# Will this change to a Trainium2 kernel pass its check?

The kernel runs 3 model parts in a row (jina, sd15, granite350) on the 8 cores of one Trainium2 chip. It is written with Tile and Bass and kept as a source tree under src/, which a build step joins into one file. The check builds it, runs it in the instruction-level simulator with the race detector on, and compares the outputs with a reference. The source before the change passes.

## The change

~~~diff
--- a/src/schedule.py
+++ b/src/schedule.py
@@ -70,131 +70,136 @@
     s_load.cross(k, None)
     j_qkv.project(k)
     j_attend.biases(k)
+    j_mixer.own_rows(k)
     g_load.past_keys(k, 0, None)
-def _units(k):
-    u = j_attend.units(k.jina.crit, 0) + j_attend.units(k.jina.rest, 3)
-    steps = (j_attend.scores, j_attend.weigh, j_attend.invert, j_attend.turn, j_attend.mix)
-    return [lambda i, *bank, f=f: f(k, u[i], *bank) for f in steps]
-def _keys(k, keys, n, bank, at=0):
+def _keys(k, n, *banks):
+    for i in range(n):
+        k.keys.send(banks[i % len(banks)])
+def _drip(k, n):
     for _ in range(n):
-        keys.send((bank, at))
-def _drip(drip, n):
-    for _ in range(n):
-        next(drip, None)
+        next(k.drip, None)
+def _attention(k):
+    crit, rest = k.jina.crit, k.jina.rest
+    u = j_attend.units(crit, 0) + j_attend.units(rest, 3)
+    pair = (k.ps.P0, k.ps.P1)
+    j_attend.scores(k, u[0], pair[0])
+    for n in range(11):
+        if n < 8:
+            j_attend.scores(k, u[n + 1], pair[(n + 1) % 2])
+        if n < 9:
+            j_attend.weigh(k, u[n], pair[n % 2])
+        if 1 <= n < 10:
+            j_attend.invert(k, u[n - 1])
+            j_attend.turn(k, u[n - 1])
+        if n >= 2:
+            j_attend.mix(k, u[n - 2])
+        if n == 4:
+            exchange.scatter(k, crit.mix_in[:], crit.mix[:])
 def _jina(k):
     t, ps = k.jina, k.ps
-    crit = t.crit
-    s, x, r, b, c = _units(k)
+    crit, rest = t.crit, t.rest
     k.keys = g_keys.drip(k)
     next(k.keys)
-    turn = lambda n: lambda: _keys(k, k.keys, n, ps.P1, 512)
-    s(0, ps.P0), s(1, ps.P1), x(0, ps.P0), x(1, ps.P1), s(2, ps.P0), r(0), r(1), b(0), x(2, ps.P0)
-    c(0), b(1), r(2), c(1), b(2), c(2)
-    exchange.scatter(k, crit.mix_in[:], crit.mix[:])
-    j_mixer.own_rows(k)
-    s_memory.make(k)
-    s(3, ps.P0), x(3, ps.P0)
+    _attention(k)
     j_mixer.project(k, crit)
     _norm(k, j_mixer.job(k, crit, "a"), lambda: warm(k, ps.P1, 3, 512), lambda: warm(k, ps.P1, 2, 512))
     exchange.gather(k, crit.all[:], crit.x1_b[:].rearrange(FLAT))
-    exchange.gather(k, k.sd15.cross[:], k.sd15.pack[:], "side")
+    exchange.scatter(k, rest.mix_in[:], rest.mix[:], "side")
     ffn.table(k, ffn.TANH)
     j_mixer.add_bias(k, crit)
-    r(3), b(3), s(4, ps.P0), x(4, ps.P0), c(3), turn(6)(), s(5, ps.P0), x(5, ps.P0)
+    s_memory.make(k)
+    warm(k, ps.P0, 5)
     s_load.feed(k, crit.all)
     g_load.past_keys(k, 1, None)
-    banks = (ps.P1[:, 0:512], 0), (ps.P1[:, 512:1024], 1), (ps.b6[:], 2)
-    ffn.whole(k, j_mixer.net(k, crit), (ps.P1, ps.b6), banks)
+    banks = (ps.b7[:], 0), (ps.P1[:, 0:512], 0), (ps.P1[:, 512:1024], 1)
+    ffn.whole(k, j_mixer.net(k, crit), (ps.P1, ps.b6, ps.b7), banks)
     ffn.table(k, ffn.LOGS)
     exchange.scatter(k, crit.sums[:], crit.all[:])
-    r(4), r(5), b(4), s(6, ps.P0), x(6, ps.P0), c(4), b(5), c(5)
-    vectors.make(k, 1, ps.b6)
+    exchange.gather(k, k.sd15.cross[:], k.sd15.pack[:], "side")
+    j_mixer.project(k, rest)
+    norm.center(k, j_mixer.job(k, rest, "a"))
+    vectors.make(k, 1, ps.b4)
+    g_load.weights(k, "q", crit.sums)
     j_mixer.total(k, crit)
-    _norm(k, j_mixer.job(k, crit, "m"), turn(2), turn(1))
+    _norm(k, j_mixer.job(k, crit, "m"), lambda: warm(k, ps.P1, 3, 512), lambda: None)
 def _sd15(k):
     t, ps, rest, crit = k.sd15, k.ps, k.jina.rest, k.jina.crit
     every, sums = t.all[:, :, 0:160], t.sums[:, :, 0:160]
-    s, x, r, b, c = _units(k)
-    turn = lambda n: lambda: _keys(k, k.keys, n, ps.P1, 512)
-    _norm(k, s_own.first_job(k, crit.y_t), turn(2), turn(1))
+    turn = lambda n: lambda: _keys(k, n, (ps.P0, 0), (ps.b4, 0), (ps.b5, 0))
+    drip = lambda n: lambda: _drip(k, n)
+    _norm(k, s_own.first_job(k, crit.y_t), lambda: warm(k, ps.P1, 3, 512), lambda: None)
     exchange.gather(k, every, t.h[:].rearrange(FLAT))
-    r(6), b(6), s(7, ps.P0), x(7, ps.P0), c(6), s(8, ps.P0), x(8, ps.P0), r(7), b(7), c(7)
+    norm.finish(k, j_mixer.job(k, rest, "a"))
+    exchange.gather(k, rest.all[:], rest.x1_b[:].rearrange(FLAT), "side")
     s_own.residual(k, crit.y_t)
+    rows_out.turn(k, crit.y_t, crit.y, 6, 32, ps.P0)
+    turn(3)()
     s_own.scores(k)
-    r(8), b(8), c(8)
-    g_load.weights(k, "q", t.qk)
+    g_load.weights(k, "kv", t.qk)
+    turn(3)()
     s_own.values(k)
     exchange.scatter(k, sums, every)
-    exchange.scatter(k, rest.mix_in[:], rest.mix[:], "side")
-    rows_out.turn(k, crit.y_t, crit.y, 6, 32, ps.P0)
-    j_mixer.project(k, rest)
-    norm.center(k, j_mixer.job(k, rest, "a"))
-    g_load.weights(k, "kvo", t.sums)
+    k.drip = ffn.drip(k, j_mixer.net(k, rest))
+    ffn.table(k, ffn.TANH)
+    drip(8)()
+    ffn.table(k, ffn.LOGS)
+    g_load.weights(k, "o", t.sums)
     s_cross.total(k)
-    norm.center(k, s_cross.job(k, "c"))
-    norm.finish(k, j_mixer.job(k, rest, "a"))
-    norm.finish(k, s_cross.job(k, "c"))
-    exchange.gather(k, rest.all[:], rest.x1_b[:].rearrange(FLAT), "side")
+    _norm(k, s_cross.job(k, "c"), drip(3), lambda: None)
     s_cross.add_bias(k, "sd15_b_co")
     s_cross.scores(k)
     ffn.table(k, ffn.TANH)
-    _keys(k, k.keys, 2, ps.P0)
+    drip(4)()
     s_cross.values(k)
     ffn.table(k, ffn.LOGS)
     s_cross.project(k)
     g_keys.rotation(k)
-    k.drip = ffn.drip(k, j_mixer.net(k, rest))
-    drip = lambda n: lambda: _drip(k.drip, n)
-    _norm(k, s_cross.job(k, "m"), drip(3), drip(3))
+    _norm(k, s_cross.job(k, "m"), drip(3), lambda: None)
     exchange.gather(k, every, t.h[:].rearrange(FLAT))
     rows_out.send(k, "j_crit", crit.y, 32, 768, k.outs[0][0:256, :])
     ffn.table(k, ffn.TANH)
     s_cross.add_bias(k, "sd15_b_down")
     j_mixer.add_bias(k, rest)
-    drip(7)()
+    drip(8)()
     g_load.past_values(k, 0, 3, t.all)
     ffn.whole(k, s_feed.net(k), (ps.P1, ps.b6, ps.b7), ((ps.b7[:], 0), (ps.P1[:, 0:512], 0), (ps.P1[:, 512:1024], 1)))
     exchange.scatter(k, sums, every)
-    drip(12)()
+    drip(10)()
+    ffn.table(k, ffn.LOGS)
     g_load.past_values(k, 3, 4, t.sums)
     g_load.weights(k, ("gate", "up", "down"), None)
     s_feed.total(k)
 def _granite(k):
     t, ps, rest, crit = k.granite, k.ps, k.jina.rest, k.jina.crit
     every, sums = t.all[:, :, 0:128], t.sums[:, :, 0:128]
-    drip = lambda n: _drip(k.drip, n)
     g_project.start(k, k.sd15.y_t)
-    drip(6)
-    ffn.table(k, ffn.LOGS)
+    _keys(k, 4, (ps.P0, 0), (ps.b7, 0))
     norm.rms(k, g_project.job(k, "a"))
-    _keys(k, k.keys, 2, ps.P0)
+    _keys(k, 2, (ps.P0, 0), (ps.b7, 0))
     g_project.project(k)
-    drip(6)
-    ffn.table(k, ffn.TANH)
+    _keys(k, 4, (ps.P0, 0), (ps.b7, 0))
+    _drip(k, 4)
     g_attend.scores(k)
-    drip(5)
+    _drip(k, 5)
     g_attend.weights(k)
-    drip(3)
+    _drip(k, 60)
+    exchange.scatter(k, rest.sums[:], rest.all[:], "side")
     g_attend.values(k)
     rows_out.turn(k, k.sd15.y_t, k.sd15.y, 5, 32, ps.P0)
-    ffn.table(k, ffn.LOGS)
-    drip(3)
     g_feed.out_project(k)
     norm.rms(k, g_project.job(k, "m"))
     exchange.gather(k, every, t.h[:].rearrange(FLAT))
-    drip(60)
-    exchange.scatter(k, rest.sums[:], rest.all[:], "side")
     rows_out.send(k, "s", k.sd15.y, 32, 640, k.outs[1][:, :])
     ffn.table(k, ffn.TANH)
+    j_mixer.total(k, rest)
+    norm.center(k, j_mixer.job(k, rest, "m"))
     ffn.whole(k, g_feed.net(k), (ps.P1, ps.b6, ps.b7), ((ps.b6[:], 0), (ps.b7[:], 0)))
     exchange.scatter(k, sums, every)
     ffn.table(k, ffn.LOGS)
-    warm(k, ps.P1, 5)
+    norm.finish(k, j_mixer.job(k, rest, "m"))
+    rows_out.turn(k, rest.y_t, rest.y, 6, 64, ps.P0)
     g_feed.total(k)
     rows_out.turn(k, t.y_t, t.y, 8, 16, ps.P1)
     rows_out.send(k, "g", t.y, 16, 1024, k.outs[2][:, :], parity=False, stream=None)
-    j_mixer.total(k, rest)
-    norm.layer(k, j_mixer.job(k, rest, "m"))
-    rows_out.turn(k, rest.y_t, rest.y, 6, 64, ps.P0)
     rows_out.send(k, "j_rest", rest.y, 64, 768, k.outs[0][256:768, :])
 
~~~

## Review

The diff reorders src/schedule.py: the rest attention moves ahead, k.drip is created earlier, s_memory.make and the rest exchanges move, and the key steps, on P1 and P0 before, go to P0, b4, b5 and b7. The first question is what surrounds these hunks before the change: which helpers and loads stand in src/schedule.py, and in which order?

~~~text
$ cat -n src/schedule.py | sed -n '1,80p'
1	from src.common import consts, exchange, ffn, norm, rows_out, vectors
2	from src.common.ctx import Ctx
3	from src.common.warm import warm
4	from src.granite import attend as g_attend
5	from src.granite import config as granite
6	from src.granite import feed as g_feed
7	from src.granite import keys as g_keys
8	from src.granite import load as g_load
9	from src.granite import plan as g_plan
10	from src.granite import project as g_project
11	from src.jina import attend as j_attend
12	from src.jina import config as jina
13	from src.jina import load as j_load
14	from src.jina import mixer as j_mixer
15	from src.jina import plan as j_plan
16	from src.jina import qkv as j_qkv
17	from src.sd15 import config as sd15
18	from src.sd15 import cross as s_cross
19	from src.sd15 import feed as s_feed
20	from src.sd15 import load as s_load
21	from src.sd15 import memory as s_memory
22	from src.sd15 import own as s_own
23	from src.sd15 import plan as s_plan
24	FLAT = "p m r -> p (m r)"
25	def run(tc, ins, outs):
26	    k = Ctx(tc, ins, outs)
27	    k.const = consts.place(k.arena)
28	    k.jina = j_plan.place(k.arena)
29	    k.sd15 = s_plan.place(k.arena, k.jina)
30	    k.granite = g_plan.place(k.arena, k.jina)
31	    k.vec_rows = vectors.table(jina.VECTORS, sd15.VECTORS + granite.VECTORS)
32	    with tc.manual_schedule():
33	        _begin(k)
34	        _jina(k)
35	        _sd15(k)
36	        _granite(k)
37	def _norm(k, job, gap, rest):
38	    norm.center(k, job)
39	    gap()
40	    norm.finish(k, job)
41	    rest()
42	def _begin(k):
43	    name = lambda layer: [n for n, _ in layer]
44	    t, ps = k.jina, k.ps
45	    j_load.keys(k)
46	    consts.make(k)
47	    k.dve.memset(k.sd15.wcq[:, :, 640:688], 0.0)
48	    k.dve.memset(t.wo_c[64:128], 0.0)
49	    for p in (t.crit, t.rest):
50	        k.dve.memset(p.mix[:], 0.0)
51	    k.pid = k.sp.partition_id()
52	    k.parity = k.sp.snap(k.pid & 1)
53	    j_load.positions(k)
54	    consts.load_own(k)
55	    j_load.others(k)
56	    vectors.load(k, name(jina.VECTORS)[:3], "act")
57	    ffn.table(k, ffn.LOGS)
58	    warm(k, ps.b7, 10)
59	    vectors.load(k, name(jina.VECTORS)[3:], "sp")
60	    j_qkv.turn(k)
61	    j_qkv.keys(k)
62	    consts.spread_own(k, ps.b6)
63	    j_attend.gaps(k)
64	    vectors.make(k, 0, ps.b7)
65	    j_load.own(k)
66	    s_load.memory(k)
67	    s_load.own(k, None)
68	    vectors.load(k, name(sd15.VECTORS + granite.VECTORS), "sp")
69	    g_keys.shift_table(k)
70	    s_load.cross(k, None)
71	    j_qkv.project(k)
72	    j_attend.biases(k)
73	    g_load.past_keys(k, 0, None)
74	def _units(k):
75	    u = j_attend.units(k.jina.crit, 0) + j_attend.units(k.jina.rest, 3)
76	    steps = (j_attend.scores, j_attend.weigh, j_attend.invert, j_attend.turn, j_attend.mix)
77	    return [lambda i, *bank, f=f: f(k, u[i], *bank) for f in steps]
78	def _keys(k, keys, n, bank, at=0):
79	    for _ in range(n):
80	        keys.send((bank, at))
~~~

Lines 37-80 show _norm as center, gap, finish, rest, and keys.send of a pair of bank and column, as in the new _keys. The diff passes crit.sums, t.qk and t.sums to g_load.weights where it earlier passed t.qk and t.sums. Where does that last argument go, and into which tiles do the loads go?

~~~text
$ cat -n src/granite/load.py | sed -n '1,70p'
1	from src.granite.config import PAIRS
2	TILED = "(t p) c -> p t c"
3	STEP = PAIRS // 4
4	def _past(k, name, parts):
5	    src = k.ins[f"granite350_{name}_past"][:, :, :, :].rearrange("b h (p a) e -> p (b h) (a e)", a=2)
6	    return [(part, part[:], src[:, STEP * i : STEP * i + STEP, :]) for i, part in enumerate(parts)]
7	def _weight(k, w, name):
8	    return w, w[:], k.ins[f"granite350_w_{name}"][:, :].rearrange(TILED, p=128)
9	def past_keys(k, half, after):
10	    k.stream.load("g_load_keys", _past(k, "k", k.granite.past)[2 * half : 2 * half + 2], after=after)
11	def past_values(k, first, last, after):
12	    k.stream.load("g_load_values", _past(k, "v", k.granite.values)[first:last], after=after)
13	def weights(k, names, after):
14	    t = k.granite
15	    tensors = {"q": t.wq, "k": t.wk, "v": t.wv, "o": t.wo, "gate": t.w_gate, "up": t.w_up, "down": t.w_down}
16	    k.stream.load("g_load_w", [_weight(k, tensors[x], x) for x in names], after=after)
~~~

The diff passes new banks to ffn.whole and creates ffn.drip earlier in _sd15, with counts of 8, 3, 4, 3, 8, 10, 4, 5 and 60. What does each step of ffn.drip issue, on which banks, and what does ffn.whole do with its bank lists?

~~~text
$ cat -n src/common/ffn.py | sed -n '40,118p'
40	def _silu(k, s, net, m, gate, up, at):
41	    w, n = net.widths[m], net.n
42	    g, _, u = (v[0:w, 0:n] for v in net.tmp[m % len(net.tmp)])
43	    k.act.wait_ge(s.PE, at)
44	    a = s.act(k.act.activation(out=u, in_=gate[0:w], func=ACT.Tanh, scale=0.5))
45	    k.dve.wait_ge(s.ACT, a)
46	    d = s.dve(k.dve.scalar_tensor_tensor(out=g, in0=u, scalar=1.0, in1=gate[0:w], op0=ALU.add, op1=ALU.mult))
47	    k.dve.wait_ge(s.DVE, d)
48	    return s.dve(k.dve.tensor_tensor(out=net.hid[m][0:w, 0:n], in0=g, in1=up[0:w], op=ALU.mult))
49	def whole(k, net, tensors, acc):
50	    ps, n, units = k.ps, net.n, len(net.widths)
51	    banks = (ps.P1[:, 0:512], ps.P1[:, 512:1024], ps.b6[:])
52	    with Section(k, "ffn", *used(k, net, range(units)), net.down, *tensors) as s:
53	        at = []
54	        for m in range(units):
55	            gate, up = banks[m][:, 0:n], banks[m][:, n : 2 * n]
56	            _acc(k, net, net.gate, m, gate)
57	            p = s.pe(_acc(k, net, net.up, m, up))
58	            at.append(_silu(k, s, net, m, gate, up, p) if net.act == "silu" else _up(k, s, net, m, up, p, *_gate(k, s, net, m, gate, p)))
59	        per, done = 512 // n, [0] * len(acc)
60	        for h in range(units):
61	            k.pe.wait_ge(s.DVE, at[h])
62	            for i, (bank, free) in enumerate(acc):
63	                if free > h:
64	                    continue
65	                tiles = range(per * i, min(per * i + per, net.tiles))
66	                for unit in range(done[i], h + 1):
67	                    last = _sums(k, net, unit, tiles, bank)
68	                done[i] = h + 1
69	                if h == units - 1:
70	                    _leave(k, s, net, tiles, bank, s.pe(last), i % 2 == 0)
71	def _sums(k, net, unit, tiles, bank):
72	    n, w = net.n, net.widths[unit]
73	    for i, m in enumerate(tiles):
74	        last = k.pe.matmul(
75	            bank[:, n * i : n * i + n], lhsT=net.down[0:w, unit, 128 * m : 128 * m + 128], rhs=net.hid[unit][0:w, 0:n],
76	            start=unit == 0 and i == 0, stop=unit == len(net.widths) - 1, skip_group_check=True,
77	        )
78	    return last
79	def _leave(k, s, net, tiles, bank, at, on_act):
80	    src = bank[:, 0 : net.n * len(tiles)].rearrange("p (m r i) -> p m r i", m=len(tiles), r=8)
81	    dst = net.out[:, tiles[0] : tiles[-1] + 1]
82	    if at:
83	        (k.act if on_act else k.dve).wait_ge(s.PE, at)
84	    if on_act:
85	        return s.act(k.act.mul(dst, src, 0.5))
86	    return s.dve(k.dve.tensor_scalar(out=dst, in0=src, scalar1=0.5, scalar2=None, op0=ALU.mult))
87	def drip(k, net):
88	    ps = k.ps
89	    for m in range(len(net.widths)):
90	        for weights, bank in ((net.gate, ps.b4), (net.up, ps.b5)):
91	            lo, w = sum(net.widths[:m]), net.widths[m]
92	            for f in range(net.tiles):
93	                with Section(k, "ffn_drip", net.every, weights, bank) as s:
94	                    s.pe(k.pe.matmul(bank[0:w], lhsT=weights[:, f, lo : lo + w], rhs=net.x(f), start=f == 0, stop=f == net.tiles - 1, skip_group_check=True))
95	                yield
96	        _drip_gate(k, net, m)
97	        _drip_up(k, net, m)
98	    for m in range(net.tiles):
99	        bank = (ps.b4, ps.b5)[m % 2]
100	        for unit in range(len(net.widths)):
101	            with Section(k, "ffn_drip", net.hid[unit], net.down, bank) as s:
102	                s.pe(_sums(k, net, unit, (m,), bank[:]))
103	            yield
104	        with Section(k, "ffn_leave", net.every, bank) as s:
105	            _leave(k, s, net, (m,), bank[:], None, m % 2 == 0)
106	def _drip_gate(k, net, m):
107	    g, q, u = net.tmp[m % len(net.tmp)]
108	    with Section(k, "ffn_gate", g, q, u, vectors.tile_of(k, f"{net.name}_b_gate"), k.ps.b4) as s:
109	        _gate(k, s, net, m, k.ps.b4[:], None)
110	def _drip_up(k, net, m):
111	    with Section(k, "ffn_up", *net.tmp[m % len(net.tmp)], net.hid[m], vectors.tile_of(k, f"{net.name}_b_up"), k.ps.b5) as s:
112	        _up(k, s, net, m, k.ps.b5[:], None, None, None)
113	def total(k, parts, out):
114	    return mm.acc(k, out, ((k.const.eye[:], parts[:, r, :]) for r in range(8)))
~~~

src/granite/load.py lines 13-16 pass after to k.stream.load; src/common/ffn.py lines 87-112 hold b4 and b5 open over several yields, so a foreign write to a bank with an open sum would break that sum. The diff also swaps the side exchanges: rest.mix_in now goes before sd15.cross. Which semaphore and buffers does exchange use for one exchange?

~~~text
$ cat -n src/common/exchange.py | sed -n '1,80p'
1	GROUP = [list(range(8))]
2	def _send(k, out, mine, stream, **pattern):
3	    with k.tc.collective(replica_groups=GROUP, shared_outs=[out], sems=1, stream=stream) as cc:
4	        (recv,) = cc.sems
5	        inc = cc.remote_dma_broadcast_einops(out, mine, remote_sem=recv, **pattern)
6	        cc.wait_inc(recv, inc, acquire=[out])
7	def gather(k, out, mine, stream=None):
8	    _send(k, out, mine, stream, repeat="R p f -> S p R f")
9	def gather_rows(k, out, mine, stream=None):
10	    _send(k, out, mine, stream, repeat="R p f -> S R p f")
11	def scatter(k, out, mine, stream=None):
12	    _send(k, out, mine, stream, rearrange="R p S f -> S p R f")
~~~

The open question from src/common/ffn.py lines 87-112 is who else uses b4, b5, b6, b7, P0 and P1, since the drip keeps b4 and b5 partly filled and the keys now go to P0, b4, b5 and b7. Which lines of src/ name these banks, and where are Section and the stream defined?

~~~text
$ grep -rnE 'ps\.(b[4-7]|P[01])|class (Section|Stream|Ctx)|ps = ' src
src/schedule.py:44:    t, ps = k.jina, k.ps
src/schedule.py:58:    warm(k, ps.b7, 10)
src/schedule.py:62:    consts.spread_own(k, ps.b6)
src/schedule.py:64:    vectors.make(k, 0, ps.b7)
src/schedule.py:76:    steps = (j_attend.scores, j_attend.weigh, j_attend.invert, j_attend.turn, j_attend.mix)
src/schedule.py:85:    t, ps = k.jina, k.ps
src/schedule.py:90:    turn = lambda n: lambda: _keys(k, k.keys, n, ps.P1, 512)
src/schedule.py:91:    s(0, ps.P0), s(1, ps.P1), x(0, ps.P0), x(1, ps.P1), s(2, ps.P0), r(0), r(1), b(0), x(2, ps.P0)
src/schedule.py:96:    s(3, ps.P0), x(3, ps.P0)
src/schedule.py:98:    _norm(k, j_mixer.job(k, crit, "a"), lambda: warm(k, ps.P1, 3, 512), lambda: warm(k, ps.P1, 2, 512))
src/schedule.py:103:    r(3), b(3), s(4, ps.P0), x(4, ps.P0), c(3), turn(6)(), s(5, ps.P0), x(5, ps.P0)
src/schedule.py:106:    banks = (ps.P1[:, 0:512], 0), (ps.P1[:, 512:1024], 1), (ps.b6[:], 2)
src/schedule.py:107:    ffn.whole(k, j_mixer.net(k, crit), (ps.P1, ps.b6), banks)
src/schedule.py:110:    r(4), r(5), b(4), s(6, ps.P0), x(6, ps.P0), c(4), b(5), c(5)
src/schedule.py:111:    vectors.make(k, 1, ps.b6)
src/schedule.py:118:    turn = lambda n: lambda: _keys(k, k.keys, n, ps.P1, 512)
src/schedule.py:121:    r(6), b(6), s(7, ps.P0), x(7, ps.P0), c(6), s(8, ps.P0), x(8, ps.P0), r(7), b(7), c(7)
src/schedule.py:129:    rows_out.turn(k, crit.y_t, crit.y, 6, 32, ps.P0)
src/schedule.py:141:    _keys(k, k.keys, 2, ps.P0)
src/schedule.py:156:    ffn.whole(k, s_feed.net(k), (ps.P1, ps.b6, ps.b7), ((ps.b7[:], 0), (ps.P1[:, 0:512], 0), (ps.P1[:, 512:1024], 1)))
src/schedule.py:170:    _keys(k, k.keys, 2, ps.P0)
src/schedule.py:179:    rows_out.turn(k, k.sd15.y_t, k.sd15.y, 5, 32, ps.P0)
src/schedule.py:189:    ffn.whole(k, g_feed.net(k), (ps.P1, ps.b6, ps.b7), ((ps.b6[:], 0), (ps.b7[:], 0)))
src/schedule.py:192:    warm(k, ps.P1, 5)
src/schedule.py:194:    rows_out.turn(k, t.y_t, t.y, 8, 16, ps.P1)
src/schedule.py:198:    rows_out.turn(k, rest.y_t, rest.y, 6, 64, ps.P0)
src/common/section.py:1:class Section:
src/common/ctx.py:3:class Ctx:
src/common/ctx.py:10:        self.ps = self.arena.ps
src/common/arena.py:41:        self.ps = SimpleNamespace()
src/common/stream.py:1:class Stream:
src/common/consts.py:14:    c.eps = {e: r.place(f"eps{e}", [128, 1], F32) for e in (1e-05, 1e-06)}
src/common/ffn.py:51:    banks = (ps.P1[:, 0:512], ps.P1[:, 512:1024], ps.b6[:])
src/common/ffn.py:88:    ps = k.ps
src/common/ffn.py:90:        for weights, bank in ((net.gate, ps.b4), (net.up, ps.b5)):
src/common/ffn.py:99:        bank = (ps.b4, ps.b5)[m % 2]
src/common/ffn.py:108:    with Section(k, "ffn_gate", g, q, u, vectors.tile_of(k, f"{net.name}_b_gate"), k.ps.b4) as s:
src/common/ffn.py:109:        _gate(k, s, net, m, k.ps.b4[:], None)
src/common/ffn.py:111:    with Section(k, "ffn_up", *net.tmp[m % len(net.tmp)], net.hid[m], vectors.tile_of(k, f"{net.name}_b_up"), k.ps.b5) as s:
src/common/ffn.py:112:        _up(k, s, net, m, k.ps.b5[:], None, None, None)
(99 lines in all)
~~~

The list showed 40 of 99 lines, so it did not show the other users of b4 and b5; it showed that src/common/ffn.py lines 88-112 use both. The diff adds vectors.make on b4. Which lines of src/ name b4 or b5, and does any run between the steps of the drip that the diff starts in _sd15?

~~~text
$ grep -rnE '\bb[45]\b' src
src/common/ffn.py:90:        for weights, bank in ((net.gate, ps.b4), (net.up, ps.b5)):
src/common/ffn.py:99:        bank = (ps.b4, ps.b5)[m % 2]
src/common/ffn.py:108:    with Section(k, "ffn_gate", g, q, u, vectors.tile_of(k, f"{net.name}_b_gate"), k.ps.b4) as s:
src/common/ffn.py:109:        _gate(k, s, net, m, k.ps.b4[:], None)
src/common/ffn.py:111:    with Section(k, "ffn_up", *net.tmp[m % len(net.tmp)], net.hid[m], vectors.tile_of(k, f"{net.name}_b_up"), k.ps.b5) as s:
src/common/ffn.py:112:        _up(k, s, net, m, k.ps.b5[:], None, None, None)
src/jina/mixer.py:8:    return (k.ps.P1, k.ps.b6) if p.part.first == 0 else (k.ps.P0, k.ps.b5)
src/jina/attend.py:52:    t, b, b4, b5, pt, diag = k.jina, u.b, k.ps.b4, k.ps.b5, k.jina.pt[u.d], k.jina.diag[u.d]
src/jina/attend.py:56:            last = mm.turn(k, b4[:, at(j)], t.p[b][:, at(j)], diag[:])
src/jina/attend.py:59:        a = s.act(k.act.copy(out=pt[:, 0:512], in_=b4[:]))
src/jina/attend.py:61:            last = mm.turn(k, b5[:, at(j)], t.p[b][:, at(4 + j)], diag[:])
src/jina/attend.py:65:        d = s.dve(k.dve.tensor_copy(out=pt[:, 512:768], in_=b5[:, 0:256]))
src/jina/attend.py:66:        s.out(s.ACT, a, b4)
src/jina/attend.py:67:        s.out(s.DVE, d, b5)
src/jina/attend.py:70:    bank = k.ps.b5 if u.c == 2 else k.ps.b7
src/jina/qkv.py:15:    used = (t.x_t, t.wq, t.wk, t.wv, t.k_ab, t.k_c, t.q_ab, t.q_c, t.v, k.const.vec[0], ps.P0, ps.P1, ps.b4, ps.b5, ps.b6, ps.b7)
src/jina/qkv.py:40:    n = s.pe(_features(k, ps.b4, t.wq, 0, 128, 384))
src/jina/qkv.py:42:    q = s.dve(k.dve.tensor_scalar(out=t.q_ab[:], in0=ps.b4[:, 0:384], scalar1=col("jina_b_q", 0, 128), scalar2=0.125, op0=ALU.add, op1=ALU.mult))
src/jina/qkv.py:46:    n = s.pe(_features(k, ps.b5, t.wq, 128, 192, 384))
src/jina/qkv.py:48:    s.dve(k.dve.tensor_scalar(out=t.q_c[:], in0=ps.b5[0:64, 0:384], scalar1=col("jina_b_q", 1, 64), scalar2=0.125, op0=ALU.add, op1=ALU.mult))
src/jina/qkv.py:49:    for i, bank in enumerate((ps.b6, ps.b7, ps.b4)):
src/jina/qkv.py:50:        if bank is ps.b4:
src/sd15/memory.py:5:    t, eye, wide, b4 = k.sd15, k.const.eye, k.ps.P0, k.ps.b4
src/sd15/memory.py:6:    with Section(k, "s_memory", t.mem, t.mem_t, t.wck, t.wcv, t.pack, eye, wide, b4) as s:
src/sd15/memory.py:14:        keys, values = b4[0:WIDTH, 0:MEM], b4[:, MEM : MEM + WIDTH]
~~~

The class grep pointed to src/common/ctx.py, src/common/section.py, src/common/arena.py and src/common/stream.py. The SBUF side is open: rest.all, rest.mix, k.granite.wq and k.granite.past may share bytes with tiles whose life the diff moves. Which regions does the placing of the granite tiles give? Line 30 of src/schedule.py names g_plan.place with k.jina.

~~~text
$ cat -n src/granite/plan.py | sed -n '1,70p'
1	from types import SimpleNamespace
2	from src.common.arena import F32
3	from src.granite.config import B, D, HEADS, KV, PAIRS, TILES
4	def place(arena, jina):
5	    t = SimpleNamespace(all=jina.crit.all, sums=jina.crit.sums, big=jina.crit.big, hid=jina.crit.hid)
6	    t.wq = arena.region("granite_wq").place("g_wq", [128, TILES, D])
7	    w = arena.region("granite_wkv")
8	    t.wk, t.wv = (w.place(f"g_w{x}", [128, TILES, 256]) for x in "kv")
9	    f = arena.region("granite_feed")
10	    t.w_gate, t.w_up = (f.place(f"g_w_{x}", [128, TILES, 256]) for x in ("gate", "up"))
11	    t.w_down = f.place("g_w_down", [128, 2, D])
12	    past, keys, values = (arena.region(f"granite_{x}") for x in ("past", "keys", "values"))
13	    cut = lambda r, x: [r.place(f"g_{x}{i}", [128, PAIRS // 4, 128]) for i in range(4)]
14	    t.past = cut(past, "past")
15	    t.keys = cut(keys, "keys")
16	    t.values = cut(values, "values")
17	    t.wo = arena.region("granite_wo").place("g_wo", [128, TILES, D])
18	    r = arena.region("granite_rotation")
19	    t.rot, t.shift = r.place("g_rot", [128, 128]), r.place("g_shift", [128, 128], F32)
20	    t.q2 = r.place("g_q2", [128, 2, B, HEADS])
21	    _rows(t, arena.region("granite_rows"))
22	    return t
23	def _rows(t, r):
24	    t.x, t.w = (r.place(f"g_{x}", [128, TILES, B], F32) for x in "xw")
25	    t.q, t.h, t.mix, t.y_t = (r.place(f"g_{x}", [128, TILES, B]) for x in ("q", "h", "mix", "y_t"))
26	    t.r = r.place("g_r", [128, 2, B], F32)
27	    t.qkv = r.place("g_qkv", [128, 12, B])
28	    t.k_new, t.v_new = (r.place(f"g_{x}_new", [64, B, KV], F32) for x in "kv")
29	    t.prod = r.place("g_prod", [64, B * HEADS])
30	    t.st, t.pt = r.place("g_st", [128, 512]), r.place("g_pt", [128, 2, B, HEADS])
31	    t.diag = [r.place(f"g_diag{i}", [128, 128]) for i in range(2)]
32	    t.low, t.high = r.place("g_low", [128, 2], F32), r.place("g_high", [128, 2])
33	    t.p_new, t.inv, t.add, t.odd = (r.place(f"g_{x}", [64, B * HEADS], F32) for x in ("p_new", "inv", "add", "odd"))
34	    t.y = r.place("g_y", [B, D])
~~~

Bank users of b4 and b5 outside src/common/ffn.py are src/jina/mixer.py line 8, src/jina/attend.py, src/jina/qkv.py and src/sd15/memory.py. src/granite/plan.py puts past, keys and values in named regions. The diff leaves ten key steps until after past_values is issued. Do values, past or the granite weight regions share bytes, and how does src/common/arena.py (named by the class grep) place them?

~~~text
$ cat -n src/common/arena.py | sed -n '1,75p'
1	from types import SimpleNamespace
2	from concourse import mybir
3	F32, BF16 = mybir.dt.float32, mybir.dt.bfloat16
4	SIZE = 212768
5	BANK = 512
6	KB = 1024
7	MAP = {
8	    "const": (0, 6),
9	    "jina_weights": (6, 27),
10	    "granite_feed": (6, 12),
11	    "jina_rows": (33, 60),
12	    "jina_attn": (93, 66),
13	    "sd15_rows": (93, 6.25),
14	    "granite_past": (99.25, 16),
15	    "granite_wq": (119, 16),
16	    "granite_wo": (135, 16),
17	    "granite_wkv": (151, 8),
18	    "sd15_weights": (159, 31),
19	    "granite_values": (159, 16),
20	    "granite_rows": (176, 13),
21	    "granite_rotation": (206, 1.75),
22	    "granite_keys": (190, 16),
23	    "sd15_memory": (190, 6),
24	}
25	class Region:
26	    def __init__(self, arena, start, size):
27	        self.arena, self.start, self.size, self.used = arena, start, size, 0
28	    def place(self, name, shape, dtype=BF16):
29	        nbytes = 4 if dtype == F32 else 2
30	        for n in shape[1:]:
31	            nbytes *= n
32	        at = self.used
33	        self.used = -(-(at + nbytes) // 32) * 32
34	        assert self.used <= self.size, f"{name}: {self.used} bytes, the region has {self.size}"
35	        return self.arena.nc.alloc_sbuf_tensor_at(name, list(shape), dtype, offset=self.arena.base + self.start + at)
36	class Arena:
37	    def __init__(self, nc):
38	        self.nc = nc
39	        self.base = -(-nc.sbuf_base // 32) * 32
40	        nc.alloc_sbuf_tensor("arena", [128, SIZE], mybir.dt.uint8)
41	        self.ps = SimpleNamespace()
42	        for i in range(2):
43	            setattr(self.ps, f"P{i}", nc.alloc_psum_tensor(f"P{i}", [128, 2 * BANK], F32))
44	        for i in range(4, 8):
45	            setattr(self.ps, f"b{i}", nc.alloc_psum_tensor(f"b{i}", [128, BANK], F32))
46	        self.consts = self.region("const")
47	    def region(self, name, skip=0):
48	        start, size = (int(n * KB) for n in MAP[name])
49	        assert start + size <= SIZE, name
50	        return Region(self, start + skip, size - skip)
~~~

src/common/arena.py lines 7-24 put granite_feed (6, 12) over jina_weights, sd15_rows, granite_past and granite_wq over jina_attn (93, 66), and granite_values over sd15_weights; granite_past and granite_keys do not meet granite_values. Which tiles of jina lie under granite_feed, granite_past and granite_wq, and are the scratch, hid and pt tiles of rest shared or doubled? Line 28 of src/schedule.py names j_plan.place.

~~~text
$ cat -n src/jina/plan.py | sed -n '1,75p'
1	from types import SimpleNamespace
2	from src.common.arena import F32
3	from src.jina.config import CRIT, D, HIDDEN, REST, TILES
4	def place(arena):
5	    t = SimpleNamespace(crit=SimpleNamespace(part=CRIT), rest=SimpleNamespace(part=REST))
6	    _attention(t, arena.region("jina_attn"))
7	    w = arena.region("jina_weights")
8	    t.wo_ab, t.wo_c = (w.place(f"j_wo_{x}", [128, 4, D]) for x in ("ab", "c"))
9	    t.w_gate, t.w_up = (w.place(f"j_w_{x}", [128, TILES, HIDDEN]) for x in ("gate", "up"))
10	    t.w_down = w.place("j_w_down", [128, HIDDEN // 128, D])
11	    r = arena.region("jina_rows")
12	    for p in (t.crit, t.rest):
13	        _rows(p, r)
14	        _feed(p, r)
15	    t.xo = r.place("j_xo", [96, D])
16	    t.xo_t = r.place("j_xo_t", [128, TILES, 96], F32)
17	    t.y_s = r.place("s_y", [32, 640])
18	    return t
19	def _attention(t, r):
20	    t.x = [r.place(f"j_x{i}", [128, D]) for i in range(6)]
21	    t.x_t = r.place("j_x_t", [128, TILES, D])
22	    t.wq, t.wk, t.wv = (r.place(f"j_w{x}", [128, TILES, 192]) for x in "qkv")
23	    at = r.used
24	    t.gap = r.place("j_gap", [128, 2, 640], F32)
25	    after, r.used = r.used, at
26	    third = r.place("j_s2", [128, D], F32), r.place("j_p2", [128, D])
27	    r.used = after
28	    t.slope = r.place("j_slope", [128, 3], F32)
29	    t.bias = [r.place(f"j_bias{c}", [128, 2, 640], F32) for c in range(3)]
30	    t.k_ab, t.k_c = r.place("j_k_ab", [128, D]), r.place("j_k_c", [64, D])
31	    t.q_ab, t.q_c = r.place("j_q_ab", [128, 384]), r.place("j_q_c", [64, 384])
32	    t.v = r.place("j_v", [128, 6, 192])
33	    t.s = [*(r.place(f"j_s{i}", [128, D], F32) for i in range(2)), third[0]]
34	    t.p = [*(r.place(f"j_p{i}", [128, D]) for i in range(2)), third[1]]
35	    t.pt = [r.place(f"j_pt{i}", [128, D]) for i in range(2)]
36	    t.diag = [r.place(f"j_diag{i}", [128, 128]) for i in range(2)]
37	    t.low, t.sum, t.inv = ([r.place(f"j_{x}{i}", [128, 1], F32) for i in range(3)] for x in ("low", "sum", "inv"))
38	def _rows(p, r):
39	    n, rows = p.part.name, p.part.rows
40	    p.mix = r.place(f"j_mix_{n}", [128, 8, rows])
41	    p.mix_in = r.place(f"j_mix_in_{n}", [128, 8, rows])
42	    p.x1 = r.place(f"j_x1_{n}", [128, TILES, rows], F32)
43	    p.x1_b = r.place(f"j_x1_b_{n}", [128, TILES, rows])
44	    p.all = r.place(f"j_all_{n}", [128, 8, TILES * rows])
45	    p.sums = r.place(f"j_sums_{n}", [128, 8, TILES * rows])
46	    p.y_t = r.place(f"j_y_t_{n}", [128, TILES, rows])
47	    p.y = r.place(f"j_y_{n}", [rows, D])
48	    p.z, p.c, p.w = (r.place(f"j_{x}_{n}", [128, TILES, rows], F32) for x in "zcw")
49	    p.z_b, p.q = (r.place(f"j_{x}_{n}", [128, TILES, rows]) for x in ("z_b", "q"))
50	    p.r = r.place(f"j_r_{n}", [128, 2, rows], F32)
51	def _feed(p, r):
52	    n, rows = p.part.name, p.part.count
53	    p.scratch = r.used
54	    p.big = [[r.place(f"j_f{i}{j}_{n}", [128, rows], F32) for i in range(3)] for j in range(2 if rows == 256 else 1)]
55	    p.hid = [r.place(f"j_hid{m}_{n}", [128, rows]) for m in range(3)]
~~~

The diff runs a rolling order with turn of unit n-1 ahead of mix of unit n-2, which the old order did not do. src/jina/attend.py lines 52-70 name b4, b5, b7 and index pt and diag by u.d and p by u.b. How are u.b and u.d cycled, and does any step write into a buffer that an earlier unit still needs?

~~~text
$ cat -n src/jina/attend.py | sed -n '1,80p'
1	from types import SimpleNamespace
2	from concourse import mybir
3	from src.common import mm, vectors
4	from src.common.section import Section
5	ACT, ALU = mybir.ActivationFunctionType, mybir.AluOpType
6	def gaps(k):
7	    t = k.jina
8	    with Section(k, "j_gaps", t.gap, k.const.sign) as s:
9	        n = s.pool(k.pool.iota(t.gap[:], [[0, 2], [2, 640]], base=-512, channel_multiplier=-2, allow_small_or_imprecise_dtypes=True))
10	        k.act.wait_ge(s.POOL, n)
11	        s.act(k.act.activation(out=t.gap[:, 0, :], in_=t.gap[:, 0, :], func=ACT.Abs))
12	        s.act(k.act.activation(out=t.gap[:, 1, :], in_=t.gap[:, 1, :], func=ACT.Abs, bias=k.const.sign[:]))
13	def biases(k):
14	    t = k.jina
15	    with Section(k, "j_bias", t.gap, t.slope, *t.bias) as s:
16	        for c in range(3):
17	            s.dve(k.dve.tensor_scalar(out=t.bias[c][:], in0=t.gap[:], scalar1=t.slope[:, c : c + 1], scalar2=None, op0=ALU.mult))
18	def window(slot):
19	    return slice(256 - 128 * slot, 640 - 128 * slot)
20	def units(p, first):
21	    return [
22	        SimpleNamespace(p=p, i=i, slot=slot, c=c, b=(first + 3 * i + c) % 3, d=(first + 3 * i + c) % 2)
23	        for i, slot in enumerate(p.part.slots) for c in range(3)
24	    ]
25	def scores(k, u, bank):
26	    t = k.jina
27	    rows = slice(64, 128) if u.c == 1 else slice(0, 64)
28	    q, key = (t.q_c, t.k_c) if u.c == 2 else (t.q_ab, t.k_ab)
29	    with Section(k, "j_scores", q, key, bank) as s:
30	        for lo, hi in ((0, 512), (512, 768)):
31	            last = k.pe.matmul(bank[:, lo:hi], lhsT=q[rows, 128 * u.slot : 128 * u.slot + 128], rhs=key[rows, lo:hi], start=True, stop=True)
32	        s.pe(last)
33	def weigh(k, u, bank):
34	    t, b = k.jina, u.b
35	    both = lambda ap: ap.rearrange("p (a j) -> p a j", a=2)
36	    with Section(k, "j_weigh", t.bias[u.c], t.s[b], t.low[b]) as s:
37	        d = s.dve(k.dve.tensor_tensor_reduce(
38	            out=both(t.s[b][:]), in0=both(bank[:, 0:768]), in1=t.bias[u.c][:, :, window(u.slot)],
39	            scale=-1.0, scalar=3.0e38, op0=ALU.add, op1=ALU.min, accum_out=t.low[b][:],
40	        ))
41	        s.out(s.DVE, d, bank)
42	        k.act.wait_ge(s.DVE, d)
43	        a = s.act(k.act.activation(out=t.p[b][:], in_=t.s[b][:], func=ACT.Exp, bias=t.low[b][:], scale=-1.0, accum_out=t.sum[b][:]))
44	        s.out(s.ACT, a, t.p[b], t.sum[b])
45	def invert(k, u):
46	    t, b, diag = k.jina, u.b, k.jina.diag[u.d]
47	    with Section(k, "j_invert", t.sum[b], t.inv[b], diag, k.const.eye) as s:
48	        d = s.dve(k.dve.reciprocal(out=t.inv[b][:], in_=t.sum[b][:]))
49	        k.dve.wait_ge(s.DVE, d)
50	        s.dve(k.dve.tensor_scalar(out=diag[:], in0=k.const.eye[:], scalar1=t.inv[b][:], scalar2=None, op0=ALU.mult))
51	def turn(k, u):
52	    t, b, b4, b5, pt, diag = k.jina, u.b, k.ps.b4, k.ps.b5, k.jina.pt[u.d], k.jina.diag[u.d]
53	    with Section(k, "j_turn", pt) as s:
54	        at = lambda j: slice(128 * j, 128 * j + 128)
55	        for j in range(4):
56	            last = mm.turn(k, b4[:, at(j)], t.p[b][:, at(j)], diag[:])
57	        n = s.pe(last)
58	        k.act.wait_ge(s.PE, n)
59	        a = s.act(k.act.copy(out=pt[:, 0:512], in_=b4[:]))
60	        for j in range(2):
61	            last = mm.turn(k, b5[:, at(j)], t.p[b][:, at(4 + j)], diag[:])
62	        n = s.pe(last)
63	        s.out(s.PE, n, t.p[b], diag)
64	        k.dve.wait_ge(s.PE, n)
65	        d = s.dve(k.dve.tensor_copy(out=pt[:, 512:768], in_=b5[:, 0:256]))
66	        s.out(s.ACT, a, b4)
67	        s.out(s.DVE, d, b5)
68	def mix(k, u):
69	    t, p, pt, half = k.jina, u.p, k.jina.pt[u.d], u.p.part.half
70	    bank = k.ps.b5 if u.c == 2 else k.ps.b7
71	    rows = slice(64, 128) if u.c == 1 else slice(0, 64)
72	    out = bank[0:64, 384:512] if u.c == 2 else bank[rows, 0:128]
73	    with Section(k, "j_mix", t.v, bank, *([k.const.vec[0], p.mix] if u.c else [])) as s:
74	        n = s.pe(mm.acc(k, out, ((t.v[:, j, 64 * u.c : 64 * u.c + 64], pt[:, 128 * j : 128 * j + 128]) for j in range(6))))
75	        s.out(s.PE, n, pt)
76	        if u.c == 0:
77	            return
78	        blocks = 128 // half
79	        dst = p.mix[:, blocks * u.i : blocks * (u.i + 1), :]
80	        split = lambda ap: ap.rearrange("p (s i) -> p s i", i=half)
~~~

src/jina/attend.py lines 20-24 cycle b by three and d by two, so turn of n-1 and mix of n-2 use different pt. src/jina/plan.py line 53 records p.scratch where big and hid begin, and src/common/arena.py line 47 has a skip. The drip now writes rest.big and rest.hid before s_cross.values. Does src/sd15/plan.py, called at line 29 of src/schedule.py with k.jina, put sd15 tiles on those bytes?

~~~text
$ cat -n src/sd15/plan.py | sed -n '1,60p'
1	from types import SimpleNamespace
2	from src.common.arena import F32
3	from src.sd15.config import D, HEADS, KEYS, MEM, ROWS, TILES, WIDTH
4	def place(arena, jina):
5	    t = SimpleNamespace(all=jina.crit.all, sums=jina.crit.sums, big=jina.crit.big, hid=jina.crit.hid, y=jina.y_s)
6	    w = arena.region("sd15_weights")
7	    t.wcq = w.place("s_wcq", [128, TILES, D + 48])
8	    t.wco = w.place("s_wco", [WIDTH, HEADS, D])
9	    t.wq, t.wk, t.wv = (w.place(f"s_w{x}", [128, TILES, WIDTH]) for x in "qkv")
10	    t.wo = w.place("s_wo", [WIDTH, D])
11	    t.w_gate, t.w_up = (w.place(f"s_w_{x}", [128, TILES, 320]) for x in ("gate", "up"))
12	    t.w_down = w.place("s_w_down", [128, 3, D])
13	    m = arena.region("sd15_memory")
14	    t.mem, t.mem_t = m.place("s_mem", [128, 768]), m.place("s_mem_t", [128, 6, 128])
15	    t.wck, t.wcv = (m.place(f"s_wc{x}", [128, 6, WIDTH]) for x in "kv")
16	    t.pack = m.place("s_pack", [128, MEM + WIDTH])
17	    t.cross = arena.consts.place("s_cross", [128, 8, MEM + WIDTH])
18	    _rows(t, arena.region("sd15_rows"))
19	    _attention(t, arena.region("jina_rows", jina.crit.scratch))
20	    return t
21	def _attention(t, r):
22	    t.qk, t.v_t = r.place("s_qk", [WIDTH, 2 * KEYS]), r.place("s_v_t", [WIDTH, KEYS])
23	    t.v = r.place("s_v", [128, 2, WIDTH])
24	    t.p, t.pt = r.place("s_p", [128, 2, KEYS]), r.place("s_pt", [128, 2, KEYS])
25	    t.mix = r.place("s_mix", [WIDTH, KEYS])
26	def _rows(t, r):
27	    t.x = r.place("s_x", [128, TILES, ROWS], F32)
28	    t.c, t.w = (r.place(f"s_{x}", [128, TILES, ROWS], F32) for x in "cw")
29	    t.h, t.q, t.z_b, t.y_t = (r.place(f"s_{x}", [128, TILES, ROWS]) for x in ("h", "q", "z_b", "y_t"))
30	    t.r = r.place("s_r", [128, 2, ROWS], F32)
31	    t.diag = [r.place(f"s_diag{i}", [128, 128]) for i in range(2)]
32	    t.low, t.neg, t.sum, t.inv = (r.place(f"s_{x}", [128, 2], F32) for x in ("low", "neg", "sum", "inv"))
33	    t.cross_q, t.cross_mix = (r.place(f"s_cross_{x}", [WIDTH, HEADS * ROWS]) for x in ("q", "mix"))
~~~

src/sd15/plan.py line 19 lays s_own tiles from crit.scratch, not rest.scratch; whether they end before rest tiles depends on KEYS, which those lines did not show. Still open are values held in P0, b5 or b7 while norm.center of rest is split from finish, and keys sent around g_project. Which functions and norm jobs in src/ take P0, b5, b6, b7 or P1 through k.ps, a Section line or a bank field?

~~~text
$ grep -rnE 'k\.ps\.(P0|P1|b5|b6|b7)|Section\(.*(ps\.|bank|P0|b7)|def (center|finish|first_job|job)\b|bank(s)?=|job\.bank|j\.bank' src
src/common/norm.py:9:def center(k, j):
src/common/norm.py:10:    t, mean = j.t, j.bank[:, 0 : j.n]
src/common/norm.py:11:    with Section(k, "center", *j.src, t.c, t.w, t.q, j.bank, k.const.ones, vectors.tile_of(k, j.gain)) as s:
src/common/norm.py:20:    t, var = j.t, j.bank[:, 0 : j.n]
src/common/norm.py:28:def finish(k, j):
src/common/norm.py:30:    with Section(k, "finish", t.w, t.q, t.r, t.c, j.bank, k.const.ones, k.const.eps[j.eps], vectors.tile_of(k, j.bias)) as s:
src/common/norm.py:43:    with Section(k, "rms", *j.src, t.w, t.q, t.r, j.bank, k.const.ones, k.const.eps[j.eps], vectors.tile_of(k, j.gain)) as s:
src/common/warm.py:4:    with Section(k, "warm", ones, bank) as s:
src/common/rows_out.py:5:    with Section(k, "rows", y_t, y, bank, k.const.eye) as s:
src/common/consts.py:26:    with Section(k, "own", c.sign_row, c.own_row, c.ones, c.sign, slope, bank) as s:
src/common/consts.py:35:    with Section(k, "consts", *c.eps.values()) as s:
src/common/vectors.py:29:    with Section(k, "vectors", c.raw[tile], c.eye, c.vec[tile], bank) as s:
src/common/ffn.py:93:                with Section(k, "ffn_drip", net.every, weights, bank) as s:
src/common/ffn.py:101:            with Section(k, "ffn_drip", net.hid[unit], net.down, bank) as s:
src/common/ffn.py:104:        with Section(k, "ffn_leave", net.every, bank) as s:
src/common/ffn.py:108:    with Section(k, "ffn_gate", g, q, u, vectors.tile_of(k, f"{net.name}_b_gate"), k.ps.b4) as s:
src/common/ffn.py:111:    with Section(k, "ffn_up", *net.tmp[m % len(net.tmp)], net.hid[m], vectors.tile_of(k, f"{net.name}_b_up"), k.ps.b5) as s:
src/common/ffn.py:112:        _up(k, s, net, m, k.ps.b5[:], None, None, None)
src/jina/mixer.py:8:    return (k.ps.P1, k.ps.b6) if p.part.first == 0 else (k.ps.P0, k.ps.b5)
src/jina/mixer.py:10:    t, bank, eye = k.jina, k.ps.P1, k.const.eye
src/jina/mixer.py:11:    with Section(k, "j_own", t.xo, t.xo_t, bank, eye, k.const.vec[0]) as s:
src/jina/mixer.py:36:def job(k, p, x):
src/jina/mixer.py:39:        z=p.z[:], z_b=p.z_b[:], src=(p.z, p.z_b), bank=banks(k, p)[1], t=p, tiles=TILES, n=p.part.rows, dim=D,
src/jina/attend.py:29:    with Section(k, "j_scores", q, key, bank) as s:
src/jina/attend.py:52:    t, b, b4, b5, pt, diag = k.jina, u.b, k.ps.b4, k.ps.b5, k.jina.pt[u.d], k.jina.diag[u.d]
src/jina/attend.py:70:    bank = k.ps.b5 if u.c == 2 else k.ps.b7
src/jina/attend.py:73:    with Section(k, "j_mix", t.v, bank, *([k.const.vec[0], p.mix] if u.c else [])) as s:
src/jina/qkv.py:7:    with Section(k, "j_turn_x", *t.x, t.x_t, k.const.eye, k.ps.P0, k.ps.P1) as s:
src/jina/qkv.py:11:    with Section(k, "j_keys", t.x_t, t.wk, k.ps.P0) as s:
src/jina/qkv.py:12:        s.pe(_features(k, k.ps.P0, t.wk, 0, 128, 768))
src/jina/qkv.py:21:        bank = (k.ps.P0, k.ps.P1)[i % 2]
src/sd15/cross.py:16:def job(k, x):
src/sd15/cross.py:19:        z=t.x[:], z_b=t.z_b[:], src=(t.x, t.z_b), bank=k.ps.b6, t=t, tiles=TILES, n=ROWS, dim=D, gain=f"sd15_g_{x}",
src/sd15/cross.py:27:    t, bank = k.sd15, k.ps.P1
src/sd15/cross.py:28:    with Section(k, "s_total_own", t.sums, t.x, k.const.eye, bank) as s:
src/sd15/cross.py:35:    with Section(k, "s_cross", t.h, t.wcq, t.cross, t.cross_q, t.low, t.neg, t.sum, t.inv, k.const.eye, ps.P1) as s:
src/sd15/cross.py:52:    with Section(k, "s_cross_values", t.cross, t.cross_mix, t.p, t.pt, *t.diag, ps.P1, ps.b6) as s:
src/sd15/cross.py:65:    t, bank = k.sd15, k.ps.P1
src/sd15/cross.py:66:    with Section(k, "s_project", t.wco, t.cross_mix, t.x, bank) as s:
src/sd15/feed.py:16:    t, bank = k.sd15, k.ps.P1
(54 lines in all)
~~~

That grep gave the norm banks: b6 for sd15.cross, b5 for rest through src/jina/mixer.py lines 8 and 39; 54 lines matched and 39 were shown, so granite is not covered. The bank of s_own.first_job, KEYS, the key generator and Section were not read. Does the changed kernel pass with the hazards closed by offsets and order, and with these left open?

## Verdict

1. The change pipelines all nine attention units, moves the rest chain earlier, spreads keys over P0, b4, b5, b7, and starts the drip earlier.
2. Attention: src/jina/attend.py lines 20-24 give b = n%3 and d = n%2. Turn of n-1 writes one pt while mix of n-2 reads the other; weigh of n uses another p. The scatter at n=4 follows mix(2).
3. Drip: src/common/ffn.py lines 87-112 keep b4 and b5 open between yields. In the b4/b5 grep, the users are ffn, mixer, attend, qkv and memory; through the diff come vectors.make and keys. In the new schedule their uses of b4 and b5 stand before the first drip step, or after drip(60) for the rest norm.
4. SBUF: granite_feed is (6, 12); wo_ab and wo_c come first in jina_weights, and project(rest) now stands earlier. granite_wq meets the third s and p and the biases; its load follows crit.sums, behind all attention. Values do not meet past or keys.
5. Key steps: old 6+3+3+2+2 = 16, new 3+3+4+2+4 = 16.
6. Weightiest risk: rest norm split between center and finish. It has its own z, c, w, q, r and b5, and no listed b5 user stands between.
7. Open: g_project's banks, the key generator, KEYS, collective semaphores. None likely fires.

Forecast: passes.

## The check

~~~text
tile_stack_jina_sd15_granite350.py: 35 modules, 1494 lines
Relative error of output 0 in the simulator: 3.980e-03
Relative error of output 1 in the simulator: 7.103e-03
Relative error of output 2 in the simulator: 7.402e-03
1 passed
~~~

## What the pass rests on

The check passed with errors of 3.980e-03, 7.103e-03 and 7.402e-03. The candidate is the bank choice: key steps after the drip has started take P0 and b7, while b4 and b5 keep sums across yields (src/common/ffn.py lines 87-95). How much of its bank does one key step write, and is it done with the bank before the next send? The name g_keys stands in line 7 of src/schedule.py.

~~~text
$ cat -n src/granite/keys.py | sed -n '1,60p'
1	import numpy as np
2	from concourse import mybir
3	from src.common import mm, vectors
4	from src.common.section import Section
5	ALU = mybir.AluOpType
6	def drip(k):
7	    t, eye = k.granite, k.const.eye
8	    bank, at = yield
9	    for i in range(16):
10	        past, keys, first = t.past[i // 4], t.keys[i // 4], 4 * (i % 4)
11	        with Section(k, "g_keys", past, keys, eye, bank) as s:
12	            for j in range(4):
13	                last = mm.turn(k, bank[:, at + 128 * j : at + 128 * j + 128], past[:, first + j, :], eye[:])
14	            n = s.pe(last)
15	            dst, src = keys[:, first : first + 4, :].rearrange("p i c -> p (i c)"), bank[:, at : at + 512]
16	            if i % 2:
17	                k.act.wait_ge(s.PE, n)
18	                s.act(k.act.copy(out=dst, in_=src))
19	            else:
20	                k.dve.wait_ge(s.PE, n)
21	                s.dve(k.dve.tensor_copy(out=dst, in_=src))
22	        bank, at = yield
23	def shift_table(k):
24	    shift = np.zeros((128, 128), np.float32)
25	    for e in range(128):
26	        shift[e, e + 32 if e % 64 < 32 else e - 32] = 1.0 if e % 64 < 32 else -1.0
27	    table = k.nc.inline_tensor(shift, name="shift_table")
28	    k.stream.load("g_load_shift", [(k.granite.shift, k.granite.shift[:], table[:, :])])
29	def rotation(k):
30	    t, c = k.granite, k.const
31	    cos, sin = (vectors.column(k, f"granite350_{x}") for x in ("cos", "sin"))
32	    with Section(k, "g_rotation", t.rot, t.shift, t.q2, c.eye, c.vec[1]) as s:
33	        d = s.dve(k.dve.tensor_scalar(out=t.shift[:], in0=t.shift[:], scalar1=sin, scalar2=None, op0=ALU.mult))
34	        k.dve.wait_ge(s.DVE, d)
35	        s.dve(k.dve.scalar_tensor_tensor(out=t.rot[:], in0=c.eye[:], scalar=cos, in1=t.shift[:], op0=ALU.mult, op1=ALU.add))
36	        s.dve(k.dve.memset(t.q2[:], 0.0))
~~~

The open question besides the key step is where the drip stands when granite begins. Which lines of src/schedule.py, now the changed file, hold the key sends and the drip counts?

~~~text
$ grep -rnE '_keys\(|drip|turn\(3\)|rotation|def _' src/schedule.py
37:def _norm(k, job, gap, rest):
42:def _begin(k):
74:    g_load.past_keys(k, 0, None)
75:def _keys(k, n, *banks):
78:def _drip(k, n):
80:        next(k.drip, None)
81:def _attention(k):
98:def _jina(k):
101:    k.keys = g_keys.drip(k)
113:    g_load.past_keys(k, 1, None)
125:def _sd15(k):
128:    turn = lambda n: lambda: _keys(k, n, (ps.P0, 0), (ps.b4, 0), (ps.b5, 0))
129:    drip = lambda n: lambda: _drip(k, n)
136:    turn(3)()
139:    turn(3)()
142:    k.drip = ffn.drip(k, j_mixer.net(k, rest))
144:    drip(8)()
148:    _norm(k, s_cross.job(k, "c"), drip(3), lambda: None)
152:    drip(4)()
156:    g_keys.rotation(k)
157:    _norm(k, s_cross.job(k, "m"), drip(3), lambda: None)
163:    drip(8)()
167:    drip(10)()
172:def _granite(k):
176:    _keys(k, 4, (ps.P0, 0), (ps.b7, 0))
178:    _keys(k, 2, (ps.P0, 0), (ps.b7, 0))
180:    _keys(k, 4, (ps.P0, 0), (ps.b7, 0))
181:    _drip(k, 4)
183:    _drip(k, 5)
185:    _drip(k, 60)
~~~

The counts of the drip also rest on the number of tiles and of hidden units of the rest net. What do TILES, HIDDEN, the parts and the net of rest in src/jina give as widths, tiles and n?

~~~text
$ grep -rnE 'TILES|HIDDEN|widths|count|every|REST|def net' src/jina
src/jina/config.py:2:D, TILES, HIDDEN, HEAD = 768, 6, 384, 64
src/jina/config.py:18:    def __init__(self, name, first, count, slots):
src/jina/config.py:19:        self.name, self.first, self.count, self.slots = name, first, count, slots
src/jina/config.py:20:        self.rows, self.half = count // 8, count // 16
src/jina/config.py:22:REST = Part("rest", 256, 512, (1, 2))
src/jina/plan.py:3:from src.jina.config import CRIT, D, HIDDEN, REST, TILES
src/jina/plan.py:5:    t = SimpleNamespace(crit=SimpleNamespace(part=CRIT), rest=SimpleNamespace(part=REST))
src/jina/plan.py:9:    t.w_gate, t.w_up = (w.place(f"j_w_{x}", [128, TILES, HIDDEN]) for x in ("gate", "up"))
src/jina/plan.py:10:    t.w_down = w.place("j_w_down", [128, HIDDEN // 128, D])
src/jina/plan.py:16:    t.xo_t = r.place("j_xo_t", [128, TILES, 96], F32)
src/jina/plan.py:21:    t.x_t = r.place("j_x_t", [128, TILES, D])
src/jina/plan.py:22:    t.wq, t.wk, t.wv = (r.place(f"j_w{x}", [128, TILES, 192]) for x in "qkv")
src/jina/plan.py:42:    p.x1 = r.place(f"j_x1_{n}", [128, TILES, rows], F32)
src/jina/plan.py:43:    p.x1_b = r.place(f"j_x1_b_{n}", [128, TILES, rows])
src/jina/plan.py:44:    p.all = r.place(f"j_all_{n}", [128, 8, TILES * rows])
src/jina/plan.py:45:    p.sums = r.place(f"j_sums_{n}", [128, 8, TILES * rows])
src/jina/plan.py:46:    p.y_t = r.place(f"j_y_t_{n}", [128, TILES, rows])
src/jina/plan.py:48:    p.z, p.c, p.w = (r.place(f"j_{x}_{n}", [128, TILES, rows], F32) for x in "zcw")
src/jina/plan.py:49:    p.z_b, p.q = (r.place(f"j_{x}_{n}", [128, TILES, rows]) for x in ("z_b", "q"))
src/jina/plan.py:52:    n, rows = p.part.name, p.part.count
src/jina/mixer.py:5:from src.jina.config import D, EPS, TILES
src/jina/mixer.py:12:        for m in range(TILES):
src/jina/mixer.py:16:        view = bank[:, 0:768].rearrange("p (m r) -> p m r", m=TILES)[:, :, 0:96]
src/jina/mixer.py:17:        s.dve(k.dve.tensor_tensor(out=t.xo_t[:], in0=view, in1=vectors.columns(k, "jina_b_o", TILES, 96), op=ALU.add))
src/jina/mixer.py:20:    view = banks(k, p)[0][:, 0 : TILES * rows].rearrange("p (m r) -> p m r", m=TILES)
src/jina/mixer.py:30:        for m in range(TILES):
src/jina/mixer.py:39:        z=p.z[:], z_b=p.z_b[:], src=(p.z, p.z_b), bank=banks(k, p)[1], t=p, tiles=TILES, n=p.part.rows, dim=D,
src/jina/mixer.py:44:        s.dve(k.dve.tensor_tensor(out=p.x1[:], in0=p.x1[:], in1=vectors.columns(k, "jina_b_down", TILES, p.part.rows), op=ALU.add))
src/jina/mixer.py:48:        _added(k, s, p, s.pe(ffn.total(k, p.sums, wide[:, 0 : TILES * p.part.rows])), p.x1[:])
src/jina/mixer.py:49:def net(k, p):
src/jina/mixer.py:51:    x = p.all[:].rearrange("p r (m i) -> p m r i", m=TILES)
src/jina/mixer.py:53:        name="jina", act="gelu", tiles=TILES, widths=(128, 128, 128), n=8 * p.part.rows, x=lambda f: x[:, f], every=p.all,
src/jina/load.py:20:        rows = ins["jina_x"][p.first : p.first + p.count, :].rearrange("(r i two) f -> r two i f", r=8, two=2)
~~~

src/granite/keys.py lines 11-21 fill 512 columns of the bank and copy them out inside one Section. The drip counts up to line 167 of src/schedule.py are 8+3+4+3+8+10 = 36, and three units of 6+6 steps are also 36. Does one key step on b4 at line 178 destroy a gate sum that line 181 still has to read?

The choice of P0 and b7 for the granite key sends guards the open sums of the drip. After 36 steps the generator rests on the last yield of unit 2: its gate sum lies in b4, and _drip_gate reads it when line 181 advances the drip. A key step on b4 at line 178 overwrites 512 columns. The key step and _drip_gate both name the bank in a Section, so a race is not likely, yet the gelu of unit 2 reads transposed past keys, and the rest rows of output 0 should be wrong.

~~~diff
--- a/src/schedule.py
+++ b/src/schedule.py
@@ -175,7 +175,7 @@
     g_project.start(k, k.sd15.y_t)
     _keys(k, 4, (ps.P0, 0), (ps.b7, 0))
     norm.rms(k, g_project.job(k, "a"))
-    _keys(k, 2, (ps.P0, 0), (ps.b7, 0))
+    _keys(k, 2, (ps.P0, 0), (ps.b4, 0))
     g_project.project(k)
     _keys(k, 4, (ps.P0, 0), (ps.b7, 0))
     _drip(k, 4)
~~~

Wrong values are likely: the kernel should build and run without a race, and output 0 should miss the reference in its rest rows, while outputs 1 and 2 should keep errors of 7.103e-03 and 7.402e-03.

~~~text
tile_stack_jina_sd15_granite350.py: 35 modules, 1494 lines
Relative error of output 0 in the simulator: 3.761e-01
Relative error of output 1 in the simulator: 7.103e-03
Relative error of output 2 in the simulator: 7.402e-03
E   AssertionError: relative error 3.760766e-01 > 2e-2 in output 0
E   assert 0.37607656442334947 < 0.02
1 failed
~~~

## Why

In src/common/ffn.py the drip builds a unit's gate sum in b4 and its up sum in b5 across yields; _drip_gate reads b4 only after the unit's twelve matmuls. In the changed src/schedule.py 36 steps have been taken when _granite begins, so the gate sum of unit 2 still waits in b4, and the key steps before line 181 use P0 and b7. Moving one of the two key steps at line 178 to b4 raised the error of output 0 from 3.980e-03 to 3.761e-01; outputs 1 and 2 kept theirs. The runs do not isolate the attention pipeline, the exchange order or the moved loads.

Before the change and in the version that passed, key steps sent while the drip held sums used banks other than b4 and b5; the version with one such step on b4 failed.

Read before the verdict: src/schedule.py:1-80, src/granite/load.py:1-70, src/common/ffn.py:40-118, src/common/exchange.py:1-80, src/granite/plan.py:1-70, src/common/arena.py:1-75, src/jina/plan.py:1-75, src/jina/attend.py:1-80, src/sd15/plan.py:1-60.
